# Will this change to a Trainium2 kernel pass its check?

The kernel runs 3 model parts in a row (pythia, phi, minicpm) on the 8 cores of one Trainium2 chip. It is written with Tile and Bass and kept as a source tree under src/, which a build step joins into one file. The check builds it, runs it in the instruction-level simulator with the race detector on, and compares the outputs with a reference. The source before the change passes.

## The change

~~~diff
--- a/src/common/packing.py
+++ b/src/common/packing.py
@@ -5,7 +5,8 @@
 WAYS = (
     (600, 5), (300, 5), (600, 3), (1024, 3), (300, 8), (600, 4), (1536, 4), (1024, 4), (600, 2), (2048, 4), (1536, 2)
 )
-SEEDS, ROUNDS, HEAT = 3, 1500, 500
+FOUND = (1024, 3, 7)
+SEEDS, ROUNDS, HEAT = 8, 5000, 500
 ORDERS = (
     lambda t: (-t[2], t[1], -t[0]),
     lambda t: (t[1], -t[2], -t[0]),
@@ -69,7 +70,7 @@
     return at
 def pack(tiles, capacity):
     low = []
-    for (small, long), seed in product(WAYS, range(SEEDS)):
+    for small, long, seed in (FOUND, *((*way, seed) for seed, way in product(range(SEEDS), WAYS))):
         bundles, members = bundle(tiles, small)
         high = {k for k, (_, first, last) in bundles.items() if last - first < long}
         orders = [sorted(bundles, key=lambda k: order(bundles[k])) for order in ORDERS]
--- a/src/main.py
+++ b/src/main.py
@@ -15,12 +15,13 @@
     "phi.begin pythia.stores phi.lift pythia.last",
     "phi.up pythia.last_stores pythia.end",
     "phi.qkv minicpm.hand minicpm.fetch pythia.stored",
-    "minicpm.cache phi.down",
-    "phi.second minicpm.prepare",
-    "minicpm.more_cache pythia.far_stores phi.values",
-    "phi.third minicpm.turn phi.third minicpm.ask phi.third minicpm.ask phi.third minicpm.ask phi.third minicpm.ask"
-    " phi.third phi.filled",
-    "minicpm.early minicpm.keys phi.third minicpm.keys phi.third minicpm.keys phi.third minicpm.keys",
+    "minicpm.cache phi.down phi.valued",
+    "minicpm.third_cache phi.down minicpm.select phi.down",
+    "minicpm.prepare phi.second minicpm.constants",
+    "minicpm.more_cache pythia.far_stores phi.open",
+    "minicpm.turn phi.third minicpm.ask phi.third minicpm.ask phi.third minicpm.ask phi.third minicpm.ask phi.asked",
+    "minicpm.early phi.third minicpm.keys phi.third minicpm.keys phi.third phi.filled",
+    "minicpm.gates minicpm.keys phi.third minicpm.keys phi.closed",
     "minicpm.score phi.settled",
     "minicpm.more",
     "minicpm.context phi.last minicpm.context phi.last",
--- a/src/minicpm/attention.py
+++ b/src/minicpm/attention.py
@@ -87,7 +87,6 @@
     scores(k, 0, 1)
     maximum(k, 0, 1)
     new_latent_columns(k)
-    k.act.preload_act_table_set("exp_and_others")
     latents(k, 2, 0, "aa")
     scores(k, 0, 2)
     maximum(k, 0, 2)
--- a/src/minicpm/config.py
+++ b/src/minicpm/config.py
@@ -22,7 +22,7 @@
 WINDOW = 32
 Q = Chunks((0, 14), (14, 20))
 GATE_UP = Chunks((0, 3), (3, 6), (6, 9), (9, 11), (11, 15), (15, 18), (18, 20))
-GATE_UP_IN = ("early", "early", "score", "score", "more", "context", "context")
+GATE_UP_IN = ("gates", "gates", "score", "score", "more", "context", "context")
 DOWN = Chunks((0, 2), (2, 4), (4, 5))
 ROW_GC = 0
 ROW_COS = ROW_GC + C
--- a/src/minicpm/constants.py
+++ b/src/minicpm/constants.py
@@ -24,22 +24,21 @@
     for half, turned, factor in ((0, 80, k.nsin[q, :]), (16, 64, sin)):
         out = k.rope[q, half : half + 16]
         dve.scalar_tensor_tensor(out, ident[q, turned : turned + 16], factor, out, ALU.mult, ALU.add)
-def new_latent_constants(k):
-    dve = k.dve
+def selections(k):
     small = k.ident[0:B, 0:B].rearrange("p (r i) -> p r i", i=BL)
     selection(k, k.ranks[:], small)
     selection(k, k.sel4[:], small.rearrange("p r i -> p i r"))
-    dve.tensor_copy(k.sel[:], k.sel4[:].unsqueeze(2).to_broadcast([B, BL, 64]))
-    rows = rows_everywhere(k)
+    k.dve.tensor_copy(k.sel[:], k.sel4[:].unsqueeze(2).to_broadcast([B, BL, 64]))
+    k.dve.tensor_scalar(k.m7[:, 0:1], k.ranks[:, CORES - 1 : CORES], -1.0, None, ALU.mult)
+    k.dve.tensor_copy(k.idp[:], k.ident[:].rearrange("p (s m) -> p s m", s=2)[:, :, 0:H])
+    selection(k, k.s4[:], k.ident[:].rearrange("p (g b) -> p b g", g=4))
+def new_latent_constants(k):
+    dve, rows = k.dve, rows_everywhere(k)
     cos, sin = rows[0:B, ROW_COS : ROW_COS + ROT], rows[0:B, ROW_SIN : ROW_SIN + ROT]
     m7 = k.ranks[:, CORES - 1 : CORES]
-    dve.tensor_scalar(k.m7[:, 0:1], m7, -1.0, None, ALU.mult)
     dve.tensor_scalar(k.cm[:, KV - ROT :], cos, -1.0, m7, ALU.add, ALU.mult)
     dve.tensor_scalar(k.cm[:, KV - ROT :], k.cm[:, KV - ROT :], 1.0, None, ALU.add)
     dve.tensor_scalar(k.sm[:, 0:16], sin[:, 0:16], k.m7[:, 0:1], None, ALU.mult)
     dve.tensor_scalar(k.sm[:, 16:32], sin[:, 0:16], m7, None, ALU.mult)
     dve.tensor_copy(k.gcb[:], rows[:, ROW_GC : ROW_GC + C])
-    dve.tensor_copy(k.idp[:], k.ident[:].rearrange("p (s m) -> p s m", s=2)[:, :, 0:H])
-def late_constants(k):
-    selection(k, k.s4[:], k.ident[:].rearrange("p (g b) -> p b g", g=4))
 
--- a/src/minicpm/front.py
+++ b/src/minicpm/front.py
@@ -4,8 +4,7 @@
 from src.common.pe import GROUPS, turn
 from src.minicpm.cache import early_latents, new_latent, new_latent_rows, rot_evacuations, rot_transposes
 from src.minicpm.config import B, BL, C, EPS, HE, HL, HQ, KV, Q, QW, ROT, ROW
-from src.minicpm.constants import fills, late_constants, new_latent_constants, rope_constants
-from src.minicpm.loads import cache
+from src.minicpm.constants import fills, rope_constants, selections
 def transpose_x(k):
     for half in range(2):
         out = k.whole16("x", half)[:, 0 : 10 * B].rearrange("p (t b) -> p t b", b=B)
@@ -64,14 +63,13 @@
     _to_sequences(k, k.kvrecv, k.kvsend)
 def send_queries(k):
     _to_sequences(k, k.qrecv, k.qsend)
+def select(k):
+    fills(k)
+    selections(k)
 def prepare(k):
-    fills(k)
     rope_constants(k)
     transpose_w_uk(k)
-    new_latent_constants(k)
-    late_constants(k)
 def turn_x(k):
-    k.stream.run("minicpm_last_cache", cache(k, 3))
     transpose_x(k)
     sum_of_squares(k)
 def rms_of_x(k):
--- a/src/minicpm/layer.py
+++ b/src/minicpm/layer.py
@@ -3,8 +3,9 @@
 from src.minicpm import config, plan
 from src.minicpm.attention import context_stage, more, score
 from src.minicpm.config import B
+from src.minicpm.constants import new_latent_constants
 from src.minicpm.ffn import ffn
-from src.minicpm.front import ask, keys, prepare, turn_x
+from src.minicpm.front import ask, keys, prepare, select, turn_x
 from src.minicpm.loads import cache as cache_loads, gate_up, query_weights, rope_keys_of_all, vectors, w_o, w_q, w_uv
 from src.minicpm.mix import mix, x2
 def hand(k):
@@ -13,18 +14,23 @@
     k.stream.run("minicpm_vectors", [*vectors(k), *w_q(k, 1)])
 def cache(k):
     k.stream.run("minicpm_cache", cache_loads(k, 0, 1))
+def third_cache(k):
+    k.stream.run("minicpm_third_cache", cache_loads(k, 2))
 def more_cache(k):
-    k.stream.run("minicpm_more_cache", [*rope_keys_of_all(k), *cache_loads(k, 2)], k.xch.last_send)
+    k.stream.run("minicpm_more_cache", [*rope_keys_of_all(k), *cache_loads(k, 3), w_uv(k)], k.xch.last_send)
 def early(k):
-    k.stream.run("minicpm_early", [w_uv(k), w_o(k), *gate_up(k, "early")])
+    k.stream.run("minicpm_early", [w_o(k)])
+def gates(k):
+    k.stream.run("minicpm_gates", gate_up(k, "gates"))
 class MiniCPM(Layer):
     NAME = "minicpm"
     TILES, BANKS, SHARDS, WARM = plan.TILES, plan.BANKS, config.SHARDS, config.WARM
     FLOWS = config.FLOWS
     STAGES = {
-        "hand": hand, "fetch": fetch, "cache": cache, "more_cache": more_cache, "prepare": prepare,
-        "early": early, "turn": turn_x, "ask": ask, "keys": keys, "score": score, "more": more,
-        "context": context_stage, "mix": mix, "x2": x2, "ffn": ffn,
+        "hand": hand, "fetch": fetch, "cache": cache, "third_cache": third_cache, "more_cache": more_cache,
+        "early": early, "gates": gates, "select": select, "prepare": prepare, "constants": new_latent_constants,
+        "turn": turn_x, "ask": ask, "keys": keys, "score": score, "more": more, "context": context_stage, "mix": mix,
+        "x2": x2, "ffn": ffn,
     }
     def start(self):
         self.banks = [self.bank("whole", [P, BANK], at=n) for n in range(8)]
--- a/src/minicpm/plan.py
+++ b/src/minicpm/plan.py
@@ -8,9 +8,9 @@
     **Q.tiles("wq", lambda n: [P, n, QW], lambda load: "fetch ask" if load else "hand ask"),
     "wkv": held([P, KD, KV], "hand ask"),
     "wuk": held([P, 2, HL * HE], "hand prepare"),
-    **{f"lat{i}": held([P, ST, C], ("cache", "cache", "more_cache", "turn")[i] + " context") for i in range(BL)},
+    **{f"lat{i}": held([P, ST, C], ("cache", "cache", "third_cache", "more_cache")[i] + " context") for i in range(BL)},
     **{f"rot{n}": held([P, 32, ROT], "more_cache keys") for n in range(2)},
-    "wuv": held([P, 2, H, HE], "early mix"),
+    "wuv": held([P, 2, H, HE], "more_cache mix"),
     "wo": held([P, 4, 5, NL], "early x2"),
     **GATE_UP.tiles("wg", lambda n: [P, 2, n, FL], lambda load: f"{GATE_UP_IN[load]} ffn"),
     **DOWN.tiles("wd", lambda n: [P, n, D], lambda load: "x2 ffn" if load == 1 else "mix ffn"),
@@ -19,18 +19,18 @@
     "rows": held([1, ROW_END], "fetch more_cache"),
     "gat": held([P, KD], "fetch turn"),
     "gmt": held([P, KD], "fetch ffn"),
-    "s4": held([P, B], "prepare ffn"),
-    "ranks": held([B, CORES], "prepare keys", F32),
-    "sel4": held([B, BL], "prepare"),
-    "sel": held([B, BL, 64], "prepare keys"),
-    "idp": held([P, 2, H], "prepare context"),
-    "gcb": held([P, C], "prepare score"),
-    "cm": held([B, KV], "prepare keys", F32),
-    "sm": held([B, ROT], "prepare keys", F32),
+    "s4": held([P, B], "select ffn"),
+    "ranks": held([B, CORES], "select keys", F32),
+    "sel4": held([B, BL], "select"),
+    "sel": held([B, BL, 64], "select keys"),
+    "idp": held([P, 2, H], "select context"),
+    "gcb": held([P, C], "constants score"),
+    "cm": held([B, KV], "select keys", F32),
+    "sm": held([B, ROT], "constants keys", F32),
     "rope": held([P, ROT], "prepare ask"),
     "cs": held([P, 2], "prepare", F32),
     "nsin": held([P, 1], "prepare", F32),
-    "m7": held([B, 2], "prepare", F32),
+    "m7": held([B, 2], "select constants", F32),
     "x": held([B, D], "hand turn"),
     "xs": held([B, NL], "hand x2"),
     "xt": held([P, KD, B], "turn ask"),
@@ -40,7 +40,7 @@
     "rab": held([B, HQ], "ask", F32),
     "rat": held([HQ, B], "ask", F32),
     "wukt": held([HE, HL, 2, P], "prepare ask"),
-    "qpart": held([P, QW + WINDOW], "prepare ask"),
+    "qpart": held([P, QW + WINDOW], "select ask"),
     "kvpart": held([P, KV], "ask"),
     "qt": held([HQ, HL * B], "ask"),
     "qsend": held([B, HL * ROW], "ask more"),
@@ -56,8 +56,8 @@
     "nlat": held([P, 2, C + ROT], "keys context"),
     "ncol": held([P, 2, 6], "score"),
     "snew": held([P, 2], "score context", F32),
-    "qe": held([P, 2, BL, 64], "prepare more"),
-    "qr": held([P, BL, 64], "prepare more"),
+    "qe": held([P, 2, BL, 64], "select more"),
+    "qr": held([P, BL, 64], "select more"),
     **{f"kt{i}": held([P, ST, P, 2], ("keys score", "keys score", "score more", "more")[i]) for i in range(BL)},
     "rott": held([P, BL * 4, P], "keys more"),
     "pm": held([P, 8, P, 2], "more context"),
@@ -100,7 +100,7 @@
     "queries": 2,
     "turned": 0,
     "absorbed": (0, 1),
-    "rope": 3,
+    "rope": 2,
     "keys": (0, 5),
     "staging": (((2, 3), (0, 1)), ((2, 3), (0, 1)), ((4, 5), (6, 7)), ((4, 5), (6, 7))),
     "position": (6, 7),
--- a/src/phi/config.py
+++ b/src/phi/config.py
@@ -16,7 +16,7 @@
 CHUNKS = D // CW
 PAIRED = ((0, 1), (2, 3), (4,))
 CUT = 2 * CW
-FILLERS = (0, 2, 3, 4, JT)
+FILLERS = (2, 2, 3, 1, 4, 2, 4, 2)
 LATER_FILLS = ((2, 0, 2), (2, 2, 3), (2, 3, 10), (3, 0, 10), (4, 0, 10))
 REST = NL - 2 * P
 MIXED = 3
--- a/src/phi/down.py
+++ b/src/phi/down.py
@@ -1,13 +1,13 @@
-from itertools import pairwise
-from src.common.base import BF16, CORES, D, P
+from src.common.base import BF16, CORES, D, KD, P
 from src.common.constants import selection
 from src.common.exchange import all_to_all, hand_on
+from src.common.pe import Weave
 from src.common.reduce import add_residual, tree_sum
 from src.phi.attention import (
     exponentiate, mix_values, row_max, scores, transpose_mix, transpose_p, transpose_qk,
 )
-from src.phi.config import AHEAD, CHUNKS, CUT, CW, FILLERS, FLOWS, HALF, JT, LATER_FILLS, NL, PAIRED, TT
-from src.phi.qkv import finish_qk, finish_v, project_qk, project_v
+from src.phi.config import AHEAD, CHUNKS, CUT, CW, FILLERS, FLOWS, HALF, JT, KC, LATER_FILLS, NL, PAIRED, TT
+from src.phi.qkv import finish_v, project_qk, project_v, take_qk, turn_qk
 from src.phi.up import finish_up
 def columns(first, later, j, c):
     at = c * CW
@@ -52,32 +52,33 @@
     tree_sum(k, k.sum[tt][:], k.recv[tt][:], k.four[tt][:], k.two[tt][:], k.total[:, tt, :])
 def down(k):
     prepare_residual(k)
-    open_down(k, 0, range(CHUNKS))
-    each = lambda j, *chunks: [hidden(k, 0, c, j, j + 1) for c in chunks or range(CHUNKS)]
-    each(0, 0, 1, 2)
+    project_v(k, 1, 0, KD // 2)
     transpose_qk(k, 0)
-    each(0, 3, 4)
-    each(1)
-    each(2, 0)
+    project_v(k, 1, KD // 2, KD)
+    finish_v(k, 1)
     scores(k, 0)
     for pair in range(2):
         row_max(k, 0, pair)
         exponentiate(k, 0, pair)
+    yield
+    open_down(k, 0, range(CHUNKS))
+    each = lambda j, *chunks: [hidden(k, 0, c, j, j + 1) for c in chunks or range(CHUNKS)]
     k.act.preload_act_table_set("gelu_apprx_tanh_and_others")
     finish_up(k, 5, 7)
-    each(2, 1, 2, 3, 4)
-    each(3)
+    for j in range(3):
+        each(j)
     transpose_p(k, 0, 0, "v")
     transpose_p(k, 0, 1, "v")
-    each(4, 0, 1, 2)
+    each(3, 0, 1, 2)
     mix_values(k, 0)
     finish_up(k, 7, JT)
+    each(3, 3, 4)
+    each(4, 0, 1, 2)
+    transpose_mix(k, 0, "v")
     each(4, 3, 4)
-    each(5, 0, 1, 2)
-    transpose_mix(k, 0, "v")
-    each(5, 3, 4)
-    each(6)
-    each(7)
+    for j in range(5, 8):
+        each(j)
+    yield
     for chunks in PAIRED:
         for c in chunks:
             hidden(k, 0, c, 8, JT)
@@ -86,49 +87,50 @@
             take_out(k, 0, c, "va"[c % 2])
     send_ahead(k)
 def second(k):
-    project_qk(k, 1, *range(4))
+    k.act.preload_act_table_set("exp_and_others")
+    project_qk(k, 1, 0, KC)
     hand_ahead(k)
-    project_qk(k, 1, 4)
-def values(k):
+    project_qk(k, 1, KC, KD)
+def open_last(k):
     k.xch.settle()
     k.xch.close()
     k.gathered = [k.nc.dram_tensor(f"phi_rows{tt}", [P, D], BF16)[:, :] for tt in range(TT)]
     shared = [*(recv[:] for recv in k.recv), *k.gathered, *k.heir.receives()]
     k.xch.open(shared, FLOWS + k.heir.FLOWS)
-    finish_qk(k, 1)
-    project_v(k, 1, 0, 20)
-    finish_v(k, 1)
 def third(k):
     open_down(k, 1, PAIRED[0])
-    fillers = pairwise(FILLERS)
-    fill(k, fillers)
+    order = [(c, j) for j in range(JT) for c in PAIRED[0]]
+    products, counts = Weave(lambda c=c, j=j: hidden(k, 1, c, j, j + 1) for c, j in order), iter(FILLERS)
+    fill = lambda: products.take(next(counts))
+    take_qk(k, 1)
+    fill()
     yield
+    fill()
+    yield
+    fill()
+    yield
+    fill()
+    turn_qk(k, 1, "p")
+    yield
+    send_partial(k, 0)
+    fill()
     transpose_qk(k, 1)
     yield
-    fill(k, fillers)
+    scores(k, 1)
+    row_max(k, 1, 0)
+    exponentiate(k, 1, 0)
+    fill()
     yield
-    fill(k, fillers)
+    row_max(k, 1, 1)
+    exponentiate(k, 1, 1)
+    fill()
+    transpose_p(k, 1, 0, "v")
     yield
-    scores(k, 1)
-    k.act.preload_act_table_set("exp_and_others")
-    yield
-    send_partial(k, 0)
-    for pair in range(2):
-        row_max(k, 1, pair)
-        exponentiate(k, 1, pair)
-    fill(k, fillers)
-    yield
-    transpose_p(k, 1, 0, "v")
     transpose_p(k, 1, 1, "a")
-    yield
     mix_values(k, 1)
-    yield
+    fill()
     transpose_mix(k, 1, "a")
     close_chunks(k, PAIRED[0])
-def fill(k, fillers):
-    j0, j1 = next(fillers)
-    for c in PAIRED[0]:
-        hidden(k, 1, c, j0, j1)
 def close_chunks(k, chunks, letters="va"):
     mixed(k, 1, chunks)
     for c, letter in zip(chunks, letters):
--- a/src/phi/layer.py
+++ b/src/phi/layer.py
@@ -1,9 +1,9 @@
 from src.common.layer import Layer
 from src.phi import config, plan
 from src.phi.config import EARLY
-from src.phi.down import down, last, leave, second, third, values
+from src.phi.down import down, last, leave, open_last, second, third
 from src.phi.loads import early_weights, first_weights, vectors
-from src.phi.out import end, rows_leave, settle, stores
+from src.phi.out import rows_leave, settle, stores, until
 from src.phi.qkv import qkv
 from src.phi.up import begin, lift, up
 def fetch(k):
@@ -23,10 +23,9 @@
     STAGES = {
         "fetch": fetch, "hand": hand, "begin": begin, "lift": lift, "up": up,
         "qkv": qkv, "down": down,
-        "second": second, "values": values, "third": third, "last": last, "leave": leave,
-        "out0": rows_leave(0), "out1": rows_leave(1),
-        "settled": settle, "filled": end, "stores": stores,
-        "end": end,
+        "second": second, "open": open_last, "third": third, "last": last, "leave": leave,
+        "out0": rows_leave(0), "out1": rows_leave(1), "settled": settle, "stores": stores,
+        "valued": until, "asked": until, "filled": until, "closed": until, "end": until,
         **{f"early{n}": early(n) for n in range(len(EARLY))},
     }
     def start(self):
--- a/src/phi/out.py
+++ b/src/phi/out.py
@@ -12,7 +12,7 @@
     return pieces
 def settle(k):
     k.xch.settle()
-def end(k):
+def until(k):
     pass
 def stores(k):
     def store(tt, queue, after=None):
--- a/src/phi/plan.py
+++ b/src/phi/plan.py
@@ -8,8 +8,11 @@
 TILES = {
     **UP.tiles("wup", lambda n: [P, n, FL], lambda load: f"{came(load)} up"),
     **QKV.tiles("wqk", lambda n: [P, 2, n, NL], lambda load: f"{came(len(UP) + load)} second"),
-    **QKV.tiles("wv", lambda n: [P, n, NL], "begin values"),
-    **{f"wda{j}": held([P, CUT], ("begin" if j < DOWN_EARLY else "up") + " filled") for j in range(JT)},
+    **QKV.tiles("wv", lambda n: [P, n, NL], "begin valued"),
+    **{
+        f"wda{j}": held([P, CUT], ("begin " if j < DOWN_EARLY else "up ") + ("filled" if j < JT - 1 else "third"))
+        for j in range(JT)
+    },
     **{f"wdb{j}": held([P, D - CUT], ("begin" if j < DOWN_EARLY else "up") + " last") for j in range(JT)},
     **{f"woa{j}": held([P, CUT], "qkv third") for j in range(MIXED)},
     **{f"wob{j}": held([P, D - CUT], "qkv last") for j in range(MIXED)},
@@ -18,17 +21,17 @@
     "gbf": held([P, KD, 2], "begin up", F32),
     "bout": held([P, 2, NL], "begin up"),
     "bsum": held([P, NL], "begin down", F32),
-    "bqkv": held([P, 3, NL], "begin values"),
+    "bqkv": held([P, 3, NL], "begin asked"),
     "bup": held([P, JT], "hand up"),
     "bupf": held([P, JT], "begin down", F32),
     "up_bias": held([P, JT], "qkv down", F32),
     "cos": held([P, TT, ROT], "hand up"),
     "sin": held([P, TT, ROT], "hand up"),
-    "cos2": held([P, TT, 2, ROT], "up values", F32),
-    "sin2": held([P, TT, 2, ROT], "up values", F32),
+    "cos2": held([P, TT, 2, ROT], "up asked", F32),
+    "sin2": held([P, TT, 2, ROT], "up asked", F32),
     **{f"x{tt}": held([P, D], "hand lift") for tt in range(TT)},
     "xg": held([P, KD, TT, P + 2], "begin up"),
-    "hT": held([P, KD, T], "up values"),
+    "hT": held([P, KD, T], "up second"),
     "stats": held([P, TT, KS, 6], "begin lift", F32),
     "mv": held([P, TT, 2], "lift", F32),
     "factors": held([P, 2, TT], "lift", F32),
@@ -38,9 +41,9 @@
     "scaled": held([P, KC, T], "up", F32),
     **{f"saved{n}": held([P, JT // 2, TT, P + 2], ("up qkv", "up down")[n], F32) for n in range(2)},
     **{f"hid{tt}": held([P, JT, P], ("qkv down", "qkv last")[tt]) for tt in range(TT)},
-    **{f"full{tt}": held([P, 2, NL], ("qkv", "values")[tt], F32) for tt in range(TT)},
-    **{f"turn_a{tt}": held([P, 2 * HL, 2 * ROT], ("qkv", "values")[tt], F32) for tt in range(TT)},
-    **{f"turn_b{tt}": held([P, 2 * HL, 2 * ROT], ("qkv", "values")[tt], F32) for tt in range(TT)},
+    **{f"full{tt}": held([P, 2, NL], ("qkv", "asked")[tt], F32) for tt in range(TT)},
+    **{f"turn_a{tt}": held([P, 2 * HL, 2 * ROT], ("qkv", "asked")[tt], F32) for tt in range(TT)},
+    **{f"turn_b{tt}": held([P, 2 * HL, 2 * ROT], ("qkv", "asked")[tt], F32) for tt in range(TT)},
     "qk": held([P, TT, 2 * HL, E], "qkv third"),
     "qkT": held([E, 2 * HL, T], "down third"),
     "v": held([P, TT, NL], "qkv third"),
@@ -48,16 +51,16 @@
     "sums": held([P, TT, HL], "down third", F32),
     "inverse": held([P, TT, HL], "down third", F32),
     "p0": held([P, HL, P], "down"),
-    "p1": held([P, HL, T], "third"),
+    "p1": held([P, HL, T], "filled third"),
     "pT0": held([P, HL, 1, P], "down"),
-    "pT1": held([P, HL, 2, P], "third"),
+    "pT1": held([P, HL, 2, P], "filled third"),
     "mix": held([P, TT, MIXED * P], "down third"),
-    **{f"mixT{tt}": held([P, MIXED, P], ("down", "third last")[tt]) for tt in range(TT)},
-    **{f"partial{tt}": held([P, D], ("down settled", "third end")[tt]) for tt in range(TT)},
-    **{f"recv{tt}": held([P, CORES, NL], f"values out{tt}") for tt in range(TT)},
+    **{f"mixT{tt}": held([P, MIXED, P], ("down", "closed last")[tt]) for tt in range(TT)},
+    **{f"partial{tt}": held([P, D], ("down settled", "closed end")[tt]) for tt in range(TT)},
+    **{f"recv{tt}": held([P, CORES, NL], f"open out{tt}") for tt in range(TT)},
     "recv_ahead": held([P, 2, NL], "qkv second"),
     "ahead": held([P, 3 * AHEAD], "down second"),
-    "mine": held([2 * AHEAD, 1, NL], "second values"),
+    "mine": held([2 * AHEAD, 1, NL], "second open"),
     "xres": held([P, TT, NL], "begin down"),
     "total": held([P, TT, NL], "down out1", F32),
     **{f"four{tt}": held([P, 4, NL], f"out{tt}") for tt in range(TT)},
@@ -71,9 +74,9 @@
     "spread": 6,
     "up": (0, 1, 2, 3, 4, 5),
     "qk": (6, 6),
-    "v": (3, 3),
+    "v": (3, 7),
     "heads": (6, 3),
-    "scores": ((7, 3), (6, 7)),
+    "scores": ((3, 7), (6, 7)),
     "probs": ((6, 7), (6, 7)),
     "mix": (3, 7),
     "turned_mix": (6, 7),
--- a/src/phi/qkv.py
+++ b/src/phi/qkv.py
@@ -1,18 +1,17 @@
-from src.common.base import BANK, P
+from src.common.base import BANK, KD, P
 from src.common.pe import k_product
 from src.common.rotary import turn_heads
-from src.phi.config import AHEAD_FLOWS, HL, KC, NL, QKV, ROT
+from src.phi.config import AHEAD_FLOWS, HL, NL, QKV, ROT
 from src.phi.loads import w_o
 from src.phi.up import finish_up
 def tokens_of(k, t, tt):
     return k.hT[:, t, tt * P : (tt + 1) * P]
-def project_qk(k, tt, *chunks):
-    if 0 in chunks:
+def project_qk(k, tt, t0, t1):
+    if t0 == 0:
         k.qk_acc[tt] = k.bank("qk", [P, 2, BANK], at=tt)
-    for c in chunks:
-        for t in range(c * KC, (c + 1) * KC):
-            for i in range(2):
-                k_product(k, k.qk_acc[tt][:, i, :NL], t, tokens_of(k, t, tt), QKV.of(k.wqk, t, 2)[:, i, :])
+    for t in range(t0, t1):
+        for i in range(2):
+            k_product(k, k.qk_acc[tt][:, i, :NL], t, tokens_of(k, t, tt), QKV.of(k.wqk, t, 2)[:, i, :])
 def project_v(k, tt, t0, t1):
     if t0 == 0:
         k.v_acc[tt] = k.bank("v", [P, NL], at=tt)
@@ -20,19 +19,22 @@
         k_product(k, k.v_acc[tt][:], t, tokens_of(k, t, tt), QKV.of(k.wv, t))
 def finish_v(k, tt):
     k.add("v", k.v[:, tt, :], k.v_acc[tt][:], k.bqkv[:, 2, :])
-def finish_qk(k, tt):
-    full, turned = k.full[tt], 2 * ROT
-    k.add("v", full[:], k.qk_acc[tt][:, :, :NL], k.bqkv[:, 0:2, :])
-    heads = full[:].rearrange("p i (h e) -> p (i h) e", h=HL)
-    scratch = k.turn_a[tt][:], k.turn_b[tt][:]
-    turn_heads(k, "v", k.qk[:, tt, :, 0:turned], heads[:, :, 0:turned], k.cos2[:, tt], k.sin2[:, tt], scratch)
-    k.copy("a", k.qk[:, tt, :, turned:], heads[:, :, turned:])
+def heads_of(k, tt):
+    return k.full[tt][:].rearrange("p i (h e) -> p (i h) e", h=HL)
+def take_qk(k, tt):
+    k.add("v", k.full[tt][:], k.qk_acc[tt][:, :, :NL], k.bqkv[:, 0:2, :])
+    k.copy("a", k.qk[:, tt, :, 2 * ROT :], heads_of(k, tt)[:, :, 2 * ROT :])
+def turn_qk(k, tt, letter):
+    scratch, turned = (k.turn_a[tt][:], k.turn_b[tt][:]), slice(0, 2 * ROT)
+    out, heads = k.qk[:, tt, :, turned], heads_of(k, tt)[:, :, turned]
+    turn_heads(k, letter, out, heads, k.cos2[:, tt], k.sin2[:, tt], scratch)
 def qkv(k):
     k.xch.open([k.recv_ahead[:], k.heir.x[:]], AHEAD_FLOWS)
     k.stream.run("phi_w_o", w_o(k))
-    project_qk(k, 0, *range(5))
+    project_qk(k, 0, 0, KD)
     finish_up(k, 0, 3)
-    finish_qk(k, 0)
+    take_qk(k, 0)
+    turn_qk(k, 0, "v")
     finish_up(k, 3, 5)
     k.act.preload_act_table_set("exp_and_others")
     project_v(k, 0, 0, 20)
~~~

## Review

The change moves tiles, stages, queue loads and PSUM banks between the stages of src/main.py. What does the whole of src/main.py show about how stages are ordered?

~~~text
$ cat -n src/main.py | sed -n '1,80p'
1	from src.common.program import run, shards_of
2	from src.minicpm.layer import MiniCPM
3	from src.phi.layer import Phi
4	from src.pythia.layer import Pythia
5	LAYERS = (Pythia, Phi, MiniCPM)
6	TIMELINE = (
7	    "pythia.head",
8	    "pythia.two",
9	    "pythia.up",
10	    "pythia.rest phi.fetch",
11	    "phi.hand pythia.down0 phi.early0 pythia.down0 phi.early0 pythia.down0 phi.early0 pythia.down0",
12	    "pythia.down1 phi.early1 pythia.down1 phi.early1 pythia.down1 phi.early1 pythia.down1",
13	    "pythia.down2 phi.early2 pythia.down2 pythia.down2 pythia.down2",
14	    "pythia.down3 phi.early3 pythia.down3" + " pythia.down3" * 6 + " pythia.far_stores",
15	    "phi.begin pythia.stores phi.lift pythia.last",
16	    "phi.up pythia.last_stores pythia.end",
17	    "phi.qkv minicpm.hand minicpm.fetch pythia.stored",
18	    "minicpm.cache phi.down",
19	    "phi.second minicpm.prepare",
20	    "minicpm.more_cache pythia.far_stores phi.values",
21	    "phi.third minicpm.turn phi.third minicpm.ask phi.third minicpm.ask phi.third minicpm.ask phi.third minicpm.ask"
22	    " phi.third phi.filled",
23	    "minicpm.early minicpm.keys phi.third minicpm.keys phi.third minicpm.keys phi.third minicpm.keys",
24	    "minicpm.score phi.settled",
25	    "minicpm.more",
26	    "minicpm.context phi.last minicpm.context phi.last",
27	    "minicpm.mix phi.out0 phi.last",
28	    "minicpm.x2 phi.last minicpm.x2",
29	    "minicpm.ffn phi.leave phi.out0 minicpm.ffn phi.stores phi.out1 phi.out1 minicpm.ffn phi.stores minicpm.ffn phi.end",
30	)
31	def input_shard_spec():
32	    return shards_of(LAYERS)
33	def tile_stack_pythia_phi_minicpm_kernel(tc, ins, outs):
34	    run(tc, LAYERS, TIMELINE, ins, outs)
~~~

src/main.py showed TIMELINE as strings of layer.stage names, lines 6 to 30, handed to run, but not how tiles are placed. How does src/common/program.py play the stages, and how does it treat a stage named several times in the timeline?

~~~text
$ cat -n src/common/program.py | sed -n '1,80p'
1	from contextlib import ExitStack
2	from inspect import isgenerator
3	from itertools import pairwise
4	from src.common import constants
5	from src.common.arena import Arena
6	from src.common.layer import Core
7	class Program:
8	    def __init__(self, ctx, tc, layers, timeline, ins, outs):
9	        plans = {"shared": (constants.TILES, {})} | {layer.NAME: (layer.TILES, layer.BANKS) for layer in layers}
10	        self.timeline, self.arena = timeline, Arena(ctx, tc, plans, timeline)
11	        core = Core(tc, self.arena)
12	        self.layers = [layer(core, inputs_of(layer.NAME, ins), out) for layer, out in zip(layers, outs)]
13	        for one, next_one in pairwise(self.layers):
14	            one.heir = next_one
15	        ctx.enter_context(tc.manual_schedule())
16	    def run(self):
17	        by_name, pieces = {k.NAME: k for k in self.layers}, {}
18	        for step, stages in enumerate(self.timeline):
19	            self.arena.step = step
20	            for stage in stages.split():
21	                if stage not in pieces:
22	                    owner, name = stage.split(".")
23	                    pieces[stage] = by_name[owner].STAGES[name](by_name[owner])
24	                if isgenerator(pieces[stage]):
25	                    pieces[stage] = next(pieces[stage], None) or pieces[stage]
26	        for stage, rest in pieces.items():
27	            assert not isgenerator(rest) or next(rest, "done") == "done", f"pieces of {stage} that the timeline lacks"
28	        self.arena.finish()
29	def inputs_of(layer, ins):
30	    return {name.removeprefix(f"{layer}_"): v for name, v in ins.items() if name.startswith(f"{layer}_")}
31	def shards_of(layers):
32	    return {f"{layer.NAME}_{name}": axes for layer in layers for name, axes in layer.SHARDS.items()}
33	def run(tc, layers, timeline, ins, outs):
34	    with ExitStack() as ctx:
35	        Program(ctx, tc, layers, timeline, ins, outs).run()
~~~

Program.run sets arena.step once per timeline string and advances generator stages piece by piece. How does src/common/arena.py turn a held string into a first and last step and tile the banks?

~~~text
$ cat -n src/common/arena.py | sed -n '1,80p'
1	from itertools import count, takewhile
2	from typing import NamedTuple
3	from src.common.base import BF16, F32, P
4	from src.common.packing import pack
5	SBUF_BYTES = 207 * 1024
6	SMALL = 400
7	BANK_BYTES = 2048
8	ALIGN = 32
9	WIDTH = {BF16: 2, F32: 4}
10	class Held(NamedTuple):
11	    shape: tuple
12	    first: str
13	    last: str
14	    dtype: object
15	    bufs: int
16	    @property
17	    def bytes(self):
18	        n = WIDTH[self.dtype]
19	        for width in self.shape[1:]:
20	            n *= width
21	        return -(-n // ALIGN) * ALIGN * self.bufs
22	def held(shape, life, dtype=BF16, bufs=1):
23	    stages = life.split()
24	    return Held(tuple(shape), stages[0], stages[-1], dtype, bufs)
25	def lives(plans, timeline):
26	    begin, steps = {}, {}
27	    for n, stages in enumerate(timeline):
28	        for stage in stages.split():
29	            begin.setdefault(stage, n)
30	            steps[stage] = n
31	    staged = {stage.split(".")[0] for stage in steps}
32	    out = {}
33	    for owner, (tiles, _) in plans.items():
34	        for name, tile in tiles.items():
35	            ends = (0, len(timeline))
36	            if owner in staged:
37	                ends = begin[f"{owner}.{tile.first}"], steps[f"{owner}.{tile.last}"]
38	            assert ends[0] <= ends[1], f"{owner}.{name} ends before it begins"
39	            out[owner, name] = (tile.bytes, ends[0], ends[1] + (tile.bytes < SMALL and ends[1] < len(timeline)))
40	    return out
41	class Arena:
42	    def __init__(self, ctx, tc, plans, timeline):
43	        self.plans, self.timeline, self.step, self.keys = plans, timeline, 0, {}
44	        self.lives = lives(plans, timeline)
45	        self.at = pack(self.lives, SBUF_BYTES)
46	        self.sbuf = ctx.enter_context(tc.sbuf_pool(name="arena", bufs=1))
47	        self.psum = ctx.enter_context(tc.psum_pool(name="banks", bufs=1))
48	    def check(self, owner, name):
49	        _, first, last = self.lives[owner, name]
50	        assert first <= self.step <= last, f"{owner}.{name} is used in '{self.timeline[self.step]}', outside its life"
51	    def check_view(self, view):
52	        self.check(*self.keys[view.tensor.name])
53	    def tile(self, owner, name):
54	        held, label = self.plans[owner][0][name], f"{owner}_{name}"
55	        at = self.at[owner, name]
56	        tile = self.sbuf.tile(list(held.shape), held.dtype, name=label, tag=label, bufs=held.bufs, offset=at)
57	        self.keys[tile[:].tensor.name] = owner, name
58	        return tile
59	    def finish(self):
60	        unused = set(self.lives) - set(self.keys.values())
61	        assert not unused, f"tiles that nothing names: {sorted(unused)}"
62	    def bank_number(self, owner, purpose, at):
63	        n = self.plans[owner][1][purpose]
64	        for key in at if isinstance(at, list) else [] if at is None else [at]:
65	            n = n[key]
66	        return n
67	    def bank(self, owner, purpose, at, shape, dtype):
68	        n = self.bank_number(owner, purpose, at)
69	        return self.psum.tile(shape, dtype, name=f"{owner}_{purpose}_b{n}", offset=n * BANK_BYTES)
70	class Series:
71	    def __init__(self, scope, name, n):
72	        self.scope, self.name, self.n = scope, name, n
73	    def __len__(self):
74	        return self.n
75	    def __getitem__(self, i):
76	        if not 0 <= i < self.n:
77	            raise IndexError(f"{self.name}{i}")
78	        return getattr(self.scope, f"{self.name}{i}")
79	class Scope:
80	    def __init__(self, arena, owner, outer=None):
~~~

The change edits the search in src/common/packing.py with a FOUND way and eight seeds. What do the lines of pack do with a placement that does or does not fit?

~~~text
$ cat -n src/common/packing.py | sed -n '70,100p'
70	def pack(tiles, capacity):
71	    low = []
72	    for (small, long), seed in product(WAYS, range(SEEDS)):
73	        bundles, members = bundle(tiles, small)
74	        high = {k for k, (_, first, last) in bundles.items() if last - first < long}
75	        orders = [sorted(bundles, key=lambda k: order(bundles[k])) for order in ORDERS]
76	        best = min(orders, key=lambda keys: top(bundles, place(bundles, keys, high, capacity)))
77	        there = anneal(bundles, best, high, capacity, seed)
78	        low.append(top(bundles, there))
79	        if low[-1] <= capacity:
80	            at = {}
81	            for key, of in members.items():
82	                for k in of:
83	                    at[k] = there[key]
84	                    there[key] += tiles[k][0]
85	            assert clash(tiles, at) is None, f"{clash(tiles, at)} share bytes"
86	            return at
87	    raise AssertionError(f"the plan takes {min(low)} of {capacity} bytes")
88	def held_at(tiles, step):
89	    return sum(size for size, first, last in tiles.values() if first <= step <= last)
~~~

The change alters the bank numbers of v and scores of phi and the held strings of many tiles. What do lines 1 to 80 of src/phi/plan.py declare, especially the banks?

~~~text
$ cat -n src/phi/plan.py | sed -n '1,80p'
1	from src.common.arena import held
2	from src.common.base import CORES, D, F32, KD, P
3	from src.phi.config import (
4	    AHEAD, CUT, DC, DOWN_EARLY, EARLY, E, FL, HL, JT, KC, KS, MIXED, NL, QKV, ROT, ROWS, T, TT, UP, UP_EARLY,
5	)
6	def came(n):
7	    return next((f"early{e}" for e, (a, b) in enumerate(EARLY) if a <= n - UP_EARLY < b), "fetch")
8	TILES = {
9	    **UP.tiles("wup", lambda n: [P, n, FL], lambda load: f"{came(load)} up"),
10	    **QKV.tiles("wqk", lambda n: [P, 2, n, NL], lambda load: f"{came(len(UP) + load)} second"),
11	    **QKV.tiles("wv", lambda n: [P, n, NL], "begin values"),
12	    **{f"wda{j}": held([P, CUT], ("begin" if j < DOWN_EARLY else "up") + " filled") for j in range(JT)},
13	    **{f"wdb{j}": held([P, D - CUT], ("begin" if j < DOWN_EARLY else "up") + " last") for j in range(JT)},
14	    **{f"woa{j}": held([P, CUT], "qkv third") for j in range(MIXED)},
15	    **{f"wob{j}": held([P, D - CUT], "qkv last") for j in range(MIXED)},
16	    "gain_bias": held([2 * KS, DC], "hand begin"),
17	    "rows": held([1, len(ROWS), NL], "hand up"),
18	    "gbf": held([P, KD, 2], "begin up", F32),
19	    "bout": held([P, 2, NL], "begin up"),
20	    "bsum": held([P, NL], "begin down", F32),
21	    "bqkv": held([P, 3, NL], "begin values"),
22	    "bup": held([P, JT], "hand up"),
23	    "bupf": held([P, JT], "begin down", F32),
24	    "up_bias": held([P, JT], "qkv down", F32),
25	    "cos": held([P, TT, ROT], "hand up"),
26	    "sin": held([P, TT, ROT], "hand up"),
27	    "cos2": held([P, TT, 2, ROT], "up values", F32),
28	    "sin2": held([P, TT, 2, ROT], "up values", F32),
29	    **{f"x{tt}": held([P, D], "hand lift") for tt in range(TT)},
30	    "xg": held([P, KD, TT, P + 2], "begin up"),
31	    "hT": held([P, KD, T], "up values"),
32	    "stats": held([P, TT, KS, 6], "begin lift", F32),
33	    "mv": held([P, TT, 2], "lift", F32),
34	    "factors": held([P, 2, TT], "lift", F32),
35	    **{f"parts{n}": held([P, 2, TT], "lift up") for n in range(2)},
36	    "spread": held([P, 2, T], "up down", F32),
37	    "shifts": held([P, KC, T], "up", F32, bufs=2),
38	    "scaled": held([P, KC, T], "up", F32),
39	    **{f"saved{n}": held([P, JT // 2, TT, P + 2], ("up qkv", "up down")[n], F32) for n in range(2)},
40	    **{f"hid{tt}": held([P, JT, P], ("qkv down", "qkv last")[tt]) for tt in range(TT)},
41	    **{f"full{tt}": held([P, 2, NL], ("qkv", "values")[tt], F32) for tt in range(TT)},
42	    **{f"turn_a{tt}": held([P, 2 * HL, 2 * ROT], ("qkv", "values")[tt], F32) for tt in range(TT)},
43	    **{f"turn_b{tt}": held([P, 2 * HL, 2 * ROT], ("qkv", "values")[tt], F32) for tt in range(TT)},
44	    "qk": held([P, TT, 2 * HL, E], "qkv third"),
45	    "qkT": held([E, 2 * HL, T], "down third"),
46	    "v": held([P, TT, NL], "qkv third"),
47	    "neg": held([P, TT, HL], "down third", F32),
48	    "sums": held([P, TT, HL], "down third", F32),
49	    "inverse": held([P, TT, HL], "down third", F32),
50	    "p0": held([P, HL, P], "down"),
51	    "p1": held([P, HL, T], "third"),
52	    "pT0": held([P, HL, 1, P], "down"),
53	    "pT1": held([P, HL, 2, P], "third"),
54	    "mix": held([P, TT, MIXED * P], "down third"),
55	    **{f"mixT{tt}": held([P, MIXED, P], ("down", "third last")[tt]) for tt in range(TT)},
56	    **{f"partial{tt}": held([P, D], ("down settled", "third end")[tt]) for tt in range(TT)},
57	    **{f"recv{tt}": held([P, CORES, NL], f"values out{tt}") for tt in range(TT)},
58	    "recv_ahead": held([P, 2, NL], "qkv second"),
59	    "ahead": held([P, 3 * AHEAD], "down second"),
60	    "mine": held([2 * AHEAD, 1, NL], "second values"),
61	    "xres": held([P, TT, NL], "begin down"),
62	    "total": held([P, TT, NL], "down out1", F32),
63	    **{f"four{tt}": held([P, 4, NL], f"out{tt}") for tt in range(TT)},
64	    **{f"two{tt}": held([P, 2, NL], f"out{tt}", F32) for tt in range(TT)},
65	    **{f"sum{tt}": held([P, NL], f"out{tt} end") for tt in range(TT)},
66	}
67	BANKS = {
68	    "wait": 0,
69	    "gains": 5,
70	    "turned": ((6, 7), (6,), (7,), (6,), (7,)),
71	    "spread": 6,
72	    "up": (0, 1, 2, 3, 4, 5),
73	    "qk": (6, 6),
74	    "v": (3, 3),
75	    "heads": (6, 3),
76	    "scores": ((7, 3), (6, 7)),
77	    "probs": ((6, 7), (6, 7)),
78	    "mix": (3, 7),
79	    "turned_mix": (6, 7),
80	    "down": ((0, 1, 2, 4, 5), (4, 5, 7, 5, 7)),
~~~

arena.py lines 25 to 50 count life in whole steps; lines 67 to 69 tile banks by fixed offset. One hazard is the accumulator qk in bank 6: its reader take_qk now follows minicpm.turn. Which banks does minicpm turn use?

~~~text
$ cat -n src/minicpm/plan.py | sed -n '80,130p'
80	    "h2t": held([P, KD, B], "ffn"),
81	    "sq2": held([P, KD, B], "ffn"),
82	    "sqs": held([P, B], "ffn"),
83	    "r2": held([P, 1], "ffn", F32),
84	    "gz": held([P, 224], "mix ffn", F32),
85	    "hid": held([P, 224], "ffn"),
86	    "hidt": held([P, KT_F, B], "ffn"),
87	    "hidr": held([REM, B], "ffn"),
88	    "psend": held([P, CORES, NB], "ffn"),
89	    "precv": held([P, CORES, NB], "more_cache ffn"),
90	    "fin": held([P, NB], "ffn"),
91	}
92	BANKS = {
93	    "whole": (0, 1, 2, 3, 4, 5, 6, 7),
94	    "wait": {"mix": 2, "x2": 0, "activation": 2, "hid": 2, "shares": 0},
95	    "x": (0, 1),
96	    "rows": 0,
97	    "rms": 2,
98	    "w_uk": (1, 2),
99	    "new": 1,
100	    "queries": 2,
101	    "turned": 0,
102	    "absorbed": (0, 1),
103	    "rope": 3,
104	    "keys": (0, 5),
105	    "staging": (((2, 3), (0, 1)), ((2, 3), (0, 1)), ((4, 5), (6, 7)), ((4, 5), (6, 7))),
106	    "position": (6, 7),
107	    "columns": 7,
108	    "received": (4, 0, 1),
109	    "scores": ((0, 1, 2, 3), (4, 5, 6, 7)),
110	    "weights": {(0, 0): (0, 1), (0, 2): (2, 3), (1, 0): (1, 3), (1, 2): (4, 5), (1, 3): (1, 3)},
111	    "context": (0, 2),
112	    "reciprocals": (2, 6),
113	    "heads": (0, 1, 2),
114	    "mix": (0, 1, 3, 4, 7),
115	    "w_o": (2, 6),
116	    "x2": (3, 4),
117	    "gate_up": 1,
118	    "squares": 7,
119	    "hid": (0, 1, 3, 4),
120	    "down": (2, 7, 0),
121	    "out": 6,
122	}
~~~

The phi bank list was shown to line 80 with qk at 6 for both halves and v at 3. What numbers do the rest of the entries, such as ahead, have?

~~~text
$ cat -n src/phi/plan.py | sed -n '80,90p'
80	    "down": ((0, 1, 2, 4, 5), (4, 5, 7, 5, 7)),
81	    "ahead": 3,
82	}
~~~

The change splits minicpm's prepare into select, prepare and constants, and takes a cache load out of turn. Which tiles and banks do turn_x and prepare touch, and in what order?

~~~text
$ cat -n src/minicpm/front.py | sed -n '1,80p'
1	from src.common.base import ACT, D, KD, P
2	from src.common.exchange import all_to_all
3	from src.common.norm import inverse_rms
4	from src.common.pe import GROUPS, turn
5	from src.minicpm.cache import early_latents, new_latent, new_latent_rows, rot_evacuations, rot_transposes
6	from src.minicpm.config import B, BL, C, EPS, HE, HL, HQ, KV, Q, QW, ROT, ROW
7	from src.minicpm.constants import fills, late_constants, new_latent_constants, rope_constants
8	from src.minicpm.loads import cache
9	def transpose_x(k):
10	    for half in range(2):
11	        out = k.whole16("x", half)[:, 0 : 10 * B].rearrange("p (t b) -> p t b", b=B)
12	        tiles = slice(10 * half, 10 * half + 10)
13	        turn(k, [(out[:, t, :], k.x[:, 10 * half + t :: KD]) for t in range(10)], k.ident[0:B, 0:B])
14	        gain = k.gat[:, tiles].unsqueeze(2).to_broadcast([P, 10, B])
15	        k.mul("v", k.xt[:, tiles, :], out, gain)
16	def sum_of_squares(k):
17	    k.act.activation(k.sqjunk[:], k.x[:], ACT.Square, accum_out=k.ssum[:])
18	def rms_to_columns(k):
19	    out = k.whole("rms")[0:HQ, 0:B]
20	    k.tr(out, k.rab[:], k.identf[0:B, 0:B])
21	    k.copy("v", k.rat[:], out)
22	def project(k, out, weights):
23	    for t in range(KD):
24	        k.mm(out[GROUPS[t % 4], :], k.xt[:, t, :], weights(t), start=t < 4)
25	def project_new_latent(k):
26	    out = k.whole("new")[:, 0:KV]
27	    project(k, out, lambda t: k.wkv[:, t, :])
28	    k.copy("a", k.kvpart[:], out)
29	def finish_new_latent(k):
30	    out = k.whole("new")[0:B, KV : 2 * KV]
31	    k.mm(out, k.s4[:], k.kvpart[:], start=True)
32	    k.act.activation(k.kvsend[:], out, ACT.Copy, scale=k.ra[:])
33	def transpose_w_uk(k):
34	    for c in range(2):
35	        out = k.whole16("w_uk", c)[0:HE, 0 : HL * P].rearrange("e (h c) -> e h c", c=P)
36	        turn(k, [(out[:, h, :], k.wuk[:, c, HE * h : HE * h + HE]) for h in range(HL)])
37	        k.copy_words("va"[c], k.wukt[:, :, c, :], out)
38	def project_queries(k):
39	    out = k.whole("queries")[:, 0:QW]
40	    project(k, out, lambda t: Q.of(k.wq, t))
41	    k.copy("v", k.qpart[:, 0:QW], out)
42	def turn_queries(k):
43	    for h in range(HL):
44	        k.mm(k.whole("turned")[:, B * h : B * h + B], k.qpart[:, HQ * h : HQ * h + P], k.s4[:], start=h == 0)
45	def queries_to_sbuf(k):
46	    heads = lambda ap: ap.rearrange("p (h b) -> p h b", b=B)
47	    q = k.whole("turned")[0:HQ, 0 : HL * B]
48	    k.mul("v", heads(k.qt[:]), heads(q), k.rat[:].unsqueeze(1).to_broadcast([HQ, HL, B]))
49	def absorb_w_uk(k):
50	    dst = k.qsend[:, 0 : HL * ROW].rearrange("b (h c) -> b h c", c=ROW)
51	    where = [(0, 0), (0, 1), (0, 2), (1, 0), (1, 1)]
52	    outs = [k.whole("absorbed", bank)[GROUPS[g], 0:C] for bank, g in where]
53	    rope = k.whole("rope")[0:B, 0 : HL * ROT].rearrange("b (h r) -> b h r", r=ROT)
54	    for h in range(HL):
55	        k.mm(outs[h], k.qt[0:HE, B * h : B * h + B], k.wukt[:, h].rearrange("e n c -> e (n c)"), start=True)
56	    for h in range(HL):
57	        k.mm(rope[:, h, :], k.qt[64:96, B * h : B * h + B], k.rope[64:96, :], start=h == 0)
58	    for h, (bank, _) in enumerate(where):
59	        k.copy("va"[bank], dst[:, h, 0:C], outs[h])
60	    k.copy("a", dst[:, :, C:ROW], rope)
61	def _to_sequences(k, there, here):
62	    all_to_all(k, there[:], here[:], "R (S i) f -> S (R i) f", i=BL)
63	def send_new_latent(k):
64	    _to_sequences(k, k.kvrecv, k.kvsend)
65	def send_queries(k):
66	    _to_sequences(k, k.qrecv, k.qsend)
67	def prepare(k):
68	    fills(k)
69	    rope_constants(k)
70	    transpose_w_uk(k)
71	    new_latent_constants(k)
72	    late_constants(k)
73	def turn_x(k):
74	    k.stream.run("minicpm_last_cache", cache(k, 3))
75	    transpose_x(k)
76	    sum_of_squares(k)
77	def rms_of_x(k):
78	    inverse_rms(k, k.ra[:], k.ssum[:], D, EPS)
79	    k.copy("v", k.rab[:], k.ra[:].to_broadcast([B, HQ]))
80	def ask(k):
~~~

The life table gives cm a start in select although the writes to it that the diff prints are in new_latent_constants. What do fills, rows_everywhere and rope_constants write, and on which engines and banks?

~~~text
$ cat -n src/minicpm/constants.py | sed -n '1,46p'
1	from src.common.base import ALU, CORES
2	from src.common.constants import selection
3	from src.minicpm.config import B, BL, C, H, KV, QW, ROT, ROW_COS, ROW_END, ROW_GC, ROW_SIN
4	def fills(k):
5	    k.pool.memset(k.qpart[:, QW:], 0.0)
6	    k.pool.memset(k.qr[:], 0.0)
7	    k.pool.memset(k.qe[:], 0.0)
8	    k.pool.memset(k.cm[:], 1.0)
9	def rows_everywhere(k):
10	    return k.whole("rows")[:, 16 : 16 + ROW_END]
11	def rope_constants(k):
12	    dve, ident = k.dve, k.ident
13	    for at in (ROW_COS, ROW_SIN):
14	        dve.tensor_copy(k.rows[:, at + 16 : at + 32], k.rows[:, at : at + 16])
15	    k.mm(rows_everywhere(k), k.ones[0:1, :], k.rows[:, 0:ROW_END], start=True)
16	    cols = k.whole("rows")
17	    for n, at in enumerate((ROW_COS, ROW_SIN)):
18	        k.mm(cols[64:96, n : n + 1], k.rows[:, at : at + 32], k.ones[0:1, 0:1])
19	    dve.tensor_copy(k.cs[64:96, :], cols[64:96, 0:2])
20	    q = slice(64, 96)
21	    cos, sin = k.cs[q, 0:1], k.cs[q, 1:2]
22	    dve.tensor_scalar(k.nsin[q, :], sin, -1.0, None, ALU.mult)
23	    dve.tensor_scalar(k.rope[q, :], ident[q, 64:96], cos, None, ALU.mult)
24	    for half, turned, factor in ((0, 80, k.nsin[q, :]), (16, 64, sin)):
25	        out = k.rope[q, half : half + 16]
26	        dve.scalar_tensor_tensor(out, ident[q, turned : turned + 16], factor, out, ALU.mult, ALU.add)
27	def new_latent_constants(k):
28	    dve = k.dve
29	    small = k.ident[0:B, 0:B].rearrange("p (r i) -> p r i", i=BL)
30	    selection(k, k.ranks[:], small)
31	    selection(k, k.sel4[:], small.rearrange("p r i -> p i r"))
32	    dve.tensor_copy(k.sel[:], k.sel4[:].unsqueeze(2).to_broadcast([B, BL, 64]))
33	    rows = rows_everywhere(k)
34	    cos, sin = rows[0:B, ROW_COS : ROW_COS + ROT], rows[0:B, ROW_SIN : ROW_SIN + ROT]
35	    m7 = k.ranks[:, CORES - 1 : CORES]
36	    dve.tensor_scalar(k.m7[:, 0:1], m7, -1.0, None, ALU.mult)
37	    dve.tensor_scalar(k.cm[:, KV - ROT :], cos, -1.0, m7, ALU.add, ALU.mult)
38	    dve.tensor_scalar(k.cm[:, KV - ROT :], k.cm[:, KV - ROT :], 1.0, None, ALU.add)
39	    dve.tensor_scalar(k.sm[:, 0:16], sin[:, 0:16], k.m7[:, 0:1], None, ALU.mult)
40	    dve.tensor_scalar(k.sm[:, 16:32], sin[:, 0:16], m7, None, ALU.mult)
41	    dve.tensor_copy(k.gcb[:], rows[:, ROW_GC : ROW_GC + C])
42	    dve.tensor_copy(k.idp[:], k.ident[:].rearrange("p (s m) -> p s m", s=2)[:, :, 0:H])
43	def late_constants(k):
44	    selection(k, k.s4[:], k.ident[:].rearrange("p (g b) -> p b g", g=4))
~~~

What do second, values, third, close_chunks and last in src/phi/down.py do?

~~~text
$ cat -n src/phi/down.py | sed -n '88,165p'
88	def second(k):
89	    project_qk(k, 1, *range(4))
90	    hand_ahead(k)
91	    project_qk(k, 1, 4)
92	def values(k):
93	    k.xch.settle()
94	    k.xch.close()
95	    k.gathered = [k.nc.dram_tensor(f"phi_rows{tt}", [P, D], BF16)[:, :] for tt in range(TT)]
96	    shared = [*(recv[:] for recv in k.recv), *k.gathered, *k.heir.receives()]
97	    k.xch.open(shared, FLOWS + k.heir.FLOWS)
98	    finish_qk(k, 1)
99	    project_v(k, 1, 0, 20)
100	    finish_v(k, 1)
101	def third(k):
102	    open_down(k, 1, PAIRED[0])
103	    fillers = pairwise(FILLERS)
104	    fill(k, fillers)
105	    yield
106	    transpose_qk(k, 1)
107	    yield
108	    fill(k, fillers)
109	    yield
110	    fill(k, fillers)
111	    yield
112	    scores(k, 1)
113	    k.act.preload_act_table_set("exp_and_others")
114	    yield
115	    send_partial(k, 0)
116	    for pair in range(2):
117	        row_max(k, 1, pair)
118	        exponentiate(k, 1, pair)
119	    fill(k, fillers)
120	    yield
121	    transpose_p(k, 1, 0, "v")
122	    transpose_p(k, 1, 1, "a")
123	    yield
124	    mix_values(k, 1)
125	    yield
126	    transpose_mix(k, 1, "a")
127	    close_chunks(k, PAIRED[0])
128	def fill(k, fillers):
129	    j0, j1 = next(fillers)
130	    for c in PAIRED[0]:
131	        hidden(k, 1, c, j0, j1)
132	def close_chunks(k, chunks, letters="va"):
133	    mixed(k, 1, chunks)
134	    for c, letter in zip(chunks, letters):
135	        take_out(k, 1, c, letter)
136	def last(k):
137	    def fill_later(n):
138	        c, j0, j1 = LATER_FILLS[n]
139	        if j0 == 0:
140	            open_down(k, 1, [c], k.heir.banks)
141	        hidden(k, 1, c, j0, j1)
142	    fill_later(0)
143	    yield
144	    fill_later(1)
145	    yield
146	    fill_later(2)
147	    close_chunks(k, [2])
148	    fill_later(3)
149	    yield
150	    close_chunks(k, [3])
151	    fill_later(4)
152	    close_chunks(k, [4], "a")
153	def leave(k):
154	    send_partial(k, 1)
155	    k.xch.hold_last(k.heir.x2_is_here, "bulk behind an urgent exchange")
~~~

The diff moves rope from bank 3 to bank 2, and plan.py has keys at 0 and 5. Which pieces do ask and keys have, and which of their banks fall beside phi down accumulators 4 and 5?

~~~text
$ cat -n src/minicpm/front.py | sed -n '77,135p'
77	def rms_of_x(k):
78	    inverse_rms(k, k.ra[:], k.ssum[:], D, EPS)
79	    k.copy("v", k.rab[:], k.ra[:].to_broadcast([B, HQ]))
80	def ask(k):
81	    project_queries(k)
82	    rms_of_x(k)
83	    project_new_latent(k)
84	    yield
85	    turn_queries(k)
86	    yield
87	    rms_to_columns(k)
88	    finish_new_latent(k)
89	    send_new_latent(k)
90	    queries_to_sbuf(k)
91	    yield
92	    absorb_w_uk(k)
93	    send_queries(k)
94	def keys(k):
95	    rot_transposes(k, 0)
96	    rot_evacuations(k, 0, "va")
97	    yield
98	    early_latents(k, 0)
99	    new_latent_rows(k)
100	    yield
101	    early_latents(k, 1)
102	    yield
103	    new_latent(k)
104	    rot_transposes(k, 1)
~~~

Keys holds banks (0, 5) in the plan while the third pieces of phi keep accumulators in 4 and 5. Which functions in src/minicpm/cache.py use keys, staging and position?

~~~text
$ cat -n src/minicpm/cache.py | sed -n '1,80p'
1	from src.common import pipeline
2	from src.common.base import ACT, ALU, CORES, F32, P
3	from src.common.norm import inverse_rms
4	from src.common.pe import turn
5	from src.common.softmax import exponentials
6	from src.minicpm.config import B, C, EPS, H, KV, ROT, SCALE
7	def rot_transposes(k, pair):
8	    slots = lambda n: k.rot[pair][:, 4 * n : 4 * n + 4, :].rearrange("p t r -> p (t r)")
9	    turn(k, [(k.whole16("keys", pair)[:, P * n : P * n + P], slots(n)) for n in range(8)])
10	def rot_evacuations(k, pair, engines):
11	    src = k.whole16("keys", pair).rearrange("p (u n i s) -> p u i n s", u=2, n=4, i=2)
12	    dst = k.rott[:, 8 * pair : 8 * pair + 8, :].rearrange("p (i n) (s u) -> p u i n s", i=2, u=2)
13	    for u in range(2):
14	        k.copy(engines[u], dst[:, u], src[:, u])
15	def _half(half):
16	    return [4 * n + 2 * half + j for n in range(4) for j in range(2)]
17	def lat_transposes(k, i, half):
18	    for n, t in enumerate(_half(half)):
19	        words = k.lat[i][:, t, :].bitcast(F32)
20	        for g in range(2):
21	            rows, out = slice(64 * g, 64 * g + 64), k.whole("staging", [i, half, g])
22	            last = k.tr(out[:, 64 * n : 64 * n + 64], words[rows, :], k.identf[rows, rows])
23	    return last
24	def lat_evacuation(k, i, half, g, letter):
25	    words = k.kt[i][:].rearrange("w t p k -> w t (p k)").bitcast(F32)
26	    dst = words.rearrange("w (n h j) p -> w h n j p", h=2, j=2)[:, half]
27	    src = k.whole("staging", [i, half, g]).rearrange("w (n j s) -> w n j s", j=2, s=64)
28	    return k.copy(letter, dst[:, :, :, 64 * g : 64 * g + 64], src)
29	def latents(k, i, half, engines):
30	    lat_transposes(k, i, half)
31	    for g, letter in enumerate(engines):
32	        lat_evacuation(k, i, half, g, letter)
33	def early_latents(k, i):
34	    def step(half):
35	        drain = lambda g, letter: (k.engine(letter), lambda: lat_evacuation(k, i, half, g, letter))
36	        banks = [k.banks[k.bank_number("staging", [i, half, g])] for g in range(2)]
37	        return lambda: lat_transposes(k, i, half), [drain(g, letter) for g, letter in enumerate("va")], banks
38	    steps = [step(half) for half in range(2)]
39	    pipeline.run(k, f"early_latents{i}", steps, len(steps), whole=[k.kt[i], k.lat[i], k.identf])
40	def new_latent_rows(k):
41	    raw, rope, spread = k.kvrecv, KV - ROT, [B, CORES, KV]
42	    k.mul("p", k.nrow[:], raw[:], k.cm[:])
43	    k.mul("p", k.nturn[:, 0:16], raw[:, rope + 16 : KV], k.sm[:, 0:16])
44	    k.mul("p", k.nturn[:, 16:32], raw[:, rope : rope + 16], k.sm[:, 16:32])
45	    k.add("p", k.nrow[:, rope:], k.nrow[:, rope:], k.nturn[:])
46	    ranks = k.ranks[:].unsqueeze(2).to_broadcast(spread)
47	    k.mul("p", k.dexp[:], k.nrow[:].unsqueeze(1).to_broadcast(spread), ranks)
48	def new_latent(k):
49	    rows = [k.whole("position", pair)[:, 0 : C + ROT] for pair in range(2)]
50	    for pair in range(2):
51	        sel = k.sel[:, 2 * pair : 2 * pair + 2, :].rearrange("q s m -> q (s m)")
52	        k.mm(rows[pair], sel, k.dexp[:].rearrange("q r j -> q (r j)"), start=True)
53	    for pair in range(2):
54	        k.act.activation(k.junk[:], rows[pair][:, 0:C], ACT.Square, accum_out=k.ssq[:, pair : pair + 1])
55	    inverse_rms(k, k.rst[:], k.ssq[:], C, EPS)
56	    for pair in range(2):
57	        k.copy("a", k.nlat[:, pair, C:], rows[pair][:, C:])
58	def new_latent_values(k):
59	    for pair in range(2):
60	        row, rms = k.whole("position", pair)[:, 0:C], k.rst[:, pair : pair + 1]
61	        k.dve.scalar_tensor_tensor(k.nlat[:, pair, 0:C], row, rms, k.gcb[:], ALU.mult, ALU.mult)
62	def new_latent_columns(k):
63	    columns = k.whole("columns")[:, 384:396]
64	    for pair in range(2):
65	        for n, cols in enumerate((slice(0, C, 2), slice(1, C, 2), slice(C + ROT - P, C + ROT))):
66	            out = columns[:, 6 * pair + 2 * n : 6 * pair + 2 * n + 2]
67	            k.mm(out, k.nlat[:, pair, cols], k.ident[:, 0:P:64], start=pair == 0 and n == 0)
68	    k.copy("v", k.ncol[:].rearrange("p a b -> p (a b)"), columns)
69	def new_scores(k):
70	    out = k.whole("columns")
71	    for s in range(2):
72	        rows = slice(64 * s, 64 * s + 64)
73	        for pair in range(2):
74	            for n in range(2):
75	                col = k.ncol[:, pair, 2 * n + s : 2 * n + s + 1]
76	                k.mm(out[rows, pair : pair + 1], k.qe[:, n, 2 * pair + s, :], col, start=pair == 0 and n == 0)
77	    for s in range(2):
78	        rows = slice(64 * s, 64 * s + 64)
79	        for pair in range(2):
80	            k.mm(out[rows, pair : pair + 1], k.qr[96:P, 2 * pair + s, :], k.ncol[96:P, pair, 4 + s : 5 + s])
~~~

The SBUF fit stays open because the annealed placement was not computed. Does the changed kernel pass the check?

## Verdict

1. The change moves phi work, cache loads, constants and lifetimes, and puts one found way and seed first in the packing search.
2. Pieces: the new third has seven yields, so eight pieces; the timeline names eight. FILLERS has eight counts summing to 20, likely 2 times JT. down has three of three.
3. Lives: arena.py line 50 asserts each lookup of a tile by name. p1, pT1 start at filled, the step of exponentiate; mixT1, partial1 at closed, the step of the last third; rows, cm, m7 cover constants.
4. Banks: qk of half 1 starts in 6 and likely spans 7. turn (0, 1), constants (0) and ahead (3) leave it intact until take_qk. Keys bank 5 is written by the fourth keys piece, after close_chunks empties 4 and 5. Rope in 2 follows the reads of queries and rms.
5. v of half 1 in 7 follows take_qk of half 0, and is read before scores.
6. Weightiest risk, still open: the fit in 207 KB; FOUND and 88 fallbacks make it likely. clash guards overlap.

Forecast: passes.

## The check

~~~text
tile_stack_pythia_phi_minicpm.py: 47 modules, 2928 lines
Relative error of output 0 in the simulator: 3.905e-03
Relative error of output 1 in the simulator: 5.795e-03
Relative error of output 2 in the simulator: 7.261e-03
1 passed
~~~

## What the pass rests on

The check passed with errors of at most 7.261e-03, agreeing with the answer given. The safety picked is the bank choice: take_qk now reads the half 1 accumulator after minicpm.turn. Does moving half 1 of the x transposes from bank 1 to bank 6 destroy that accumulator, and does the check report it as a bad read?

The change lets the half 1 qk accumulator, opened at bank 6 in phi.second, live across minicpm.turn until take_qk in the first phi.third. What guards it is that transpose_x uses banks 0 and 1. With the second x bank set to 6, its transposes write that bank between the last project_qk and take_qk. Order on the engines does not help, because the read comes after the overwrite in program order. take_qk on DVE should then read bytes last written through another tensor.

~~~diff
--- a/src/minicpm/plan.py
+++ b/src/minicpm/plan.py
@@ -92,7 +92,7 @@
 BANKS = {
     "whole": (0, 1, 2, 3, 4, 5, 6, 7),
     "wait": {"mix": 2, "x2": 0, "activation": 2, "hid": 2, "shares": 0},
-    "x": (0, 1),
+    "x": (0, 6),
     "rows": 0,
     "rms": 2,
     "w_uk": (1, 2),
~~~

Bad read: the build should pass, and the simulator should stop at the add of take_qk in src/phi/qkv.py, saying that the PSUM bytes of bank 6 potentially conflict with a minicpm whole bank tile.

~~~text
tile_stack_pythia_phi_minicpm.py: 47 modules, 2928 lines
E   concourse.bass_interp.DeadlockException: Deadlock detected!
E   Tile minicpm_whole_b6_106 (needed by I-8429, InstMatmult from src/common/layer.py:25) is waiting for a slot of tag 'offset=12288 bytes=2048 bufs=1 align_bytes=32' of pool 'banks' (bufs=1); live tiles on the bytes of that tag's free slots: phi_qk_b6_8333.
E   Tile minicpm_wo_8544 (needed by I-10509, InstRemoteWaitInc from src/common/stream.py:22) is waiting for a slot of tag 'minicpm_wo' (without tag= or offset=, a tile's tag is its name) of pool 'arena' (bufs=1); live tiles on the bytes of that tag's free slots: minicpm_wq0_8068.
E   If tiles on the same bytes must be live at the same time, give one of them other bytes, for example with offset= or a larger ring window.
Core 0 deadlocked waiting for tile slot minicpm_whole_b6_106 (space=PSUM, bytes=262144, tag=Some("offset=12288 bytes=2048 bufs=1 align_bytes=32_banks_98")) in I-8429
Core 0 deadlocked waiting for tile slot minicpm_wo_8544 (space=SB, bytes=1638400, tag=Some("minicpm_wo_arena_95")) in I-10509
(cores stuck: [0]; every core's waits and its program are in check.log)
1 failed
~~~

## Why

In the changed kernel, phi.second opens the half 1 qk accumulator at PSUM bank 6. take_qk, which reads it, stands after minicpm.turn, whose transposes use banks 0 and 1. That version passed. With "x" at (0, 6) the build deadlocked: a matmul needed minicpm_whole_b6, which waited while phi_qk_b6 was live on its bytes, and take_qk stood later in the source. The runs isolate neither the other edits nor the SBUF packing.

The verdict was right. The try slipped in taking the transposes to overwrite bank 6 and leave take_qk a bad read; Tile's scheduler refused the build, so nothing ran.

In these runs the kernel passed with the x transposes in banks 0 and 1, and the build failed with one half in bank 6 between the half 1 qk products and take_qk.

Read before the verdict: src/main.py:1-80, src/common/program.py:1-80, src/common/arena.py:1-80, src/common/packing.py:70-100, src/phi/plan.py:1-80, src/minicpm/plan.py:80-130, src/phi/plan.py:80-90, src/minicpm/front.py:1-80, src/minicpm/constants.py:1-46, src/phi/down.py:88-165, src/minicpm/front.py:77-135, src/minicpm/cache.py:1-80.
